# Will this change to a Trainium2 kernel pass its check?

The kernel runs 3 model parts in a row (bertb, ebf, cerebras) on the 8 cores of one Trainium2 chip. It is written with Tile and Bass and kept as a source tree under src/, which a build step joins into one file. The check builds it, runs it in the instruction-level simulator with the race detector on, and compares the outputs with a reference. The source before the change passes.

## The change

~~~diff
--- a/src/bertb/attention.py
+++ b/src/bertb/attention.py
@@ -1,6 +1,6 @@
 from src.bertb import qkv
 from src.bertb.config import HEADS, PARTS, T
-from src.common.attention import Group, Pipeline, Unit
+from src.common.attention_twice import Group, TwoPass
 from src.common.types import P
 def run(ctx):
     nc, mem = ctx.nc, ctx.mem
@@ -10,10 +10,9 @@
         mix = mem[f"b.mix{part}"]
         nc.gpsimd.memset(mix[64:, :, 1, :], 0.0)
         for head in range(HEADS):
-            units = [Unit(qT[:, head, start + i * P : start + (i + 1) * P], kT[:, head // 2, :]) for i in range(tiles)]
             base = head % 2 * 64
             out = mix[base : base + 64, :, head // 2, :].rearrange("p c (i u) -> p c i u", i=tiles)
-            groups.append(Group(units, [v[:, t, head, :] for t in range(T // P)], out, "(i c u) -> c i u", mix[:]))
-    pipe = Pipeline(ctx, "b", groups, qkv.values(ctx), P, T, ((0, 3), (3, 3)), 5, lambda u, c: ("dve", "act")[c])
-    pipe.run([qT[:], kT[:], v[:], ctx.consts.ident[:]])
+            values = [v[:, t, head, :] for t in range(T // P)]
+            groups.append(Group(qT[:, head, start : start + tiles * P], kT[:, head, :], 64 - base, values, out, "(i c u) -> c i u", mix[:]))
+    TwoPass(ctx, "b", groups, qkv.values(ctx), T).run([kT[:], v[:], ctx.consts.ident[:]], qT[:])
 
--- a/src/bertb/loads.py
+++ b/src/bertb/loads.py
@@ -11,13 +11,16 @@
             stream.load(tile, [(tile[:], part_rows(ctx, part).rearrange("(u h i) d -> h u i d", h=2, i=m)[h])])
             if h == 0 and part == "B":
                 weight(ctx, "b.wk", "bertb_w_k")
+                _columns(ctx)
+    for n in "qv":
+        weight(ctx, f"b.w{n}", f"bertb_w_{n}")
+    stream.load(mem["b.bv"], [repeated(mem["b.bv"], ins["bertb_b_v"])])
+def _columns(ctx):
+    ins = ctx.ins
     cols = ctx.share["b.cols"] = Columns(ctx, "b", {
         "q0": column(ins["bertb_b_q"][:P]), "q1": column(ins["bertb_b_q"][P:]),
         "k0": column(ins["bertb_b_k"][:P]), "k1": column(ins["bertb_b_k"][P:]), "up": spread(ins["bertb_b_up"])})
-    cols.load(ctx)
-    for n in "qv":
-        weight(ctx, f"b.w{n}", f"bertb_w_{n}")
-    stream.load(mem["b.bv"], [repeated(mem["b.bv"], ins["bertb_b_v"])])
+    ctx.stream.load(cols.raw, list(cols.loads()))
 def part_rows(ctx, part):
     x = ctx.ins["bertb_x"]
     return x[:A_TOKENS, :] if part == "A" else x[A_TOKENS:, :]
--- a/src/bertb/plan.py
+++ b/src/bertb/plan.py
@@ -11,12 +11,12 @@
         Buf("b.raw", (32,), "b.in", "b.qkv"),
         Buf("b.cols", (32,), "b.in", "b.up", F32),
         Buf("b.rows", (2, D), "b.in", "b.down", parts=1),
-        Buf("b.kT", (2, T), "b.qkv", "b.att"),
+        Buf("b.kT", (HEADS, T), "b.qkv", "b.att"),
         Buf("b.qT", (HEADS, T // 2), "b.qkv", "b.att"),
         Buf("b.v", (T // 128, HEADS, 128), "b.qkv", "b.att"),
-        *(Buf(f"b.p{i}", (T,), "b.att", "b.att") for i in range(4)),
         *(Buf(f"b.pT{i}", (T // 128, 384), "b.att", "b.att") for i in range(2)),
-        Buf("b.peak", (4,), "b.att", "b.att", F32),
+        Buf("b.part", (2, 3, 3), "b.att", "b.att", F32),
+        Buf("b.top", (2, 3), "b.att", "b.att"),
         *(Buf(f"b.{n}", (384,), "b.att", "b.att", F32, parts=64) for n in ("log", "inv")),
         Buf("b.wo", (8, D), "b.in", "b.mix"),
         Buf("b.wup", (KT, FF), "b.in", "b.up"),
--- a/src/bertb/qkv.py
+++ b/src/bertb/qkv.py
@@ -1,5 +1,5 @@
 import concourse.bass as bass
-from src.bertb.config import GROUP, KT, T
+from src.bertb.config import GROUP, HEADS, KT, T
 from src.common import evac
 from src.common.arena import Ring
 from src.common.attention import Values
@@ -10,9 +10,13 @@
 COLUMNS = ((0, "B", 0), (0, "A", 384), (1, "B", 640), (1, "A", 1024))
 HALF = T // 2
 def prepare(ctx):
-    ctx.nc.gpsimd.memset(ctx.mem["b.qT"][:], 0.0)
-    ctx.nc.gpsimd.memset(ctx.mem["b.kT"][64:, 1, :], 0.0)
-    ctx.nc.gpsimd.memset(ctx.mem["b.v"][:, :, :, 64:], 1.0)
+    nc, mem = ctx.nc, ctx.mem
+    nc.gpsimd.memset(mem["b.kT"][:], 0.0)
+    for head in range(HEADS):
+        row = 64 - head % 2 * 64
+        nc.gpsimd.memset(mem["b.kT"][row : row + 1, head, :], 1.0)
+    nc.gpsimd.memset(mem["b.qT"][:], 0.0)
+    nc.gpsimd.memset(mem["b.v"][:, :, :, 64:], 1.0)
 def run(ctx):
     mem, cols = ctx.mem, ctx.share["b.cols"]
     turns, acc = Ring(mem, (4, 5, 6, 7)), Ring(mem, (0, 1, 2, 3))
@@ -26,7 +30,9 @@
         n = tiles * P
         for slot, parts in ((0, P), (1, 64)):
             ps = _project(ctx, acc, "k", slot, parts, xT[:, :, start : start + n])
-            evac.add_bias(ctx.nc, "act", mem["b.kT"][:parts, slot, start : start + n], ps, cols.col(f"k{slot}", 0, parts))
+            for base in range(0, parts, 64):
+                out = mem["b.kT"][base : base + 64, 2 * slot + base // 64, start : start + n]
+                evac.add_bias(ctx.nc, "act", out, ps[base : base + 64], cols.col(f"k{slot}", 0, 64, base))
     own = HALF * (ctx.pid % 2)
     for start, n in ((384, 256), (0, 384)):
         for slot, parts in ((0, P), (1, 64)):
--- a/src/common/attention.py
+++ b/src/common/attention.py
@@ -1,7 +1,7 @@
 from dataclasses import dataclass
 from src.common import evac, softmax
 from src.common.matmul import accumulate, chunks
-from src.common.types import AF, ALU, BF16, P
+from src.common.types import BF16, P
 ENGINES = ("dve", "act")
 @dataclass
 class Unit:
@@ -167,10 +167,7 @@
     def _queue(self, engine):
         return self.nc.vector if engine == "dve" else self.nc.scalar
     def _value_copy(self, i):
-        out = self.values.out[i]
-        in_ = self._value_bank(i).rearrange("p t (h e) -> p t h e", h=out.shape[2])
-        self.nc.vector.wait_ge(self.sem["V"], i + 1)
-        self.nc.vector.tensor_tensor(out=out, in0=in_, in1=self.values.bias, op=ALU.add).then_inc(self.sem["B"], 1)
+        softmax.biased_values(self.nc, self.sem, i, self.values, self._value_bank(i))
     def _peak(self, u):
         nc, i = self.nc, u % 4
         nc.vector.wait_ge(self.sem["S"], u + 1)
@@ -195,19 +192,7 @@
             out = self.pT[g % 2][:, a : a + m, i * self.n : (i + 1) * self.n]
             evac.copy(self.nc, engine, out, self.t[:, :m, :]).then_inc(self.sem[engine], 1)
     def _invert(self, g):
-        nc, sem, width = self.nc, self.sem, len(self.groups[g].units) * self.n
-        nc.scalar.wait_ge(sem["A"], g + 1)
-        nc.scalar.activation(self.log[:64, :width], self.acc[64:, :width], AF.Ln).then_inc(sem["L"], 1)
-        nc.scalar.wait_ge(sem["L"], 2 * g + 1)
-        if g:
-            nc.scalar.wait_ge(sem["N"], g)
-        nc.scalar.activation(self.inv[:64, :width], self.log[:64, :width], AF.Exp, scale=-1.0).then_inc(sem["L"], 1)
+        softmax.invert_sums(self.nc, self.sem, g, self.acc, self.log, self.inv, len(self.groups[g].units) * self.n)
     def _normalize(self, g):
-        nc, group = self.nc, self.groups[g]
-        width = len(group.units) * self.n
-        nc.vector.wait_ge(self.sem["L"], 2 * g + 2)
-        left, right = group.order.split("->")
-        sizes = dict(zip(right.split(), group.out.shape[1:]))
-        in0, in1 = (ap[:64, :width].rearrange(f"p {left}-> p {right}", **sizes) for ap in (self.acc, self.inv))
-        nc.vector.tensor_tensor(out=group.out, in0=in0, in1=in1, op=ALU.mult).then_inc(self.sem["N"], 1)
+        softmax.scale_rows(self.nc, self.sem, g, self.groups[g], self.acc, self.inv, len(self.groups[g].units) * self.n)
 
--- /dev/null
+++ b/src/common/attention_twice.py
@@ -0,0 +1,187 @@
+from dataclasses import dataclass
+from src.common import softmax
+from src.common.matmul import accumulate, chunks
+from src.common.types import AF, ALU, AX, P
+@dataclass
+class Group:
+    q: object
+    k: object
+    row: int
+    v: list
+    out: object
+    order: str
+    tile: object
+    @property
+    def width(self):
+        return self.q.shape[1]
+    @property
+    def units(self):
+        return self.width // P
+class TwoPass:
+    RING = 3
+    SLOTS = ((3, 4), (5, 6))
+    def __init__(self, ctx, name, groups, values, keys):
+        self.ctx, self.nc, self.groups, self.values, self.keys = ctx, ctx.nc, groups, values, keys
+        mem, self.tiles = ctx.mem, keys // P
+        self.ring = [mem.bank(b, (P, 512)) for b in range(self.RING)]
+        self.slots = [mem.bank(a, (P, 1024)) for a, _ in self.SLOTS]
+        self.acc = mem.bank(7, (P, 512))
+        self.pT = [mem[f"{name}.pT{i}"] for i in range(2)]
+        self.part, self.top, self.log, self.inv = (mem[f"{name}.{n}"] for n in ("part", "top", "log", "inv"))
+        self.sem = {k: ctx.tc.alloc_semaphore(f"{name}_{k}") for k in "SMCXEALNVB"}
+        self.pieces = chunks(keys, 512)
+        self.entries = [e for g, x in enumerate(groups) for e in (*(("max", g, u, c) for u in range(x.units) for c in range(len(self.pieces))), ("row", g))]
+        self.entry = {e: n for n, e in enumerate(self.entries)}
+        self.steps = [(g, a, n) for g, x in enumerate(groups) for a, n in chunks(self.tiles, 1024 // (512 if x.width > 256 else 256))]
+        self.step = {(g, a): i for i, (g, a, _) in enumerate(self.steps)}
+    def run(self, reads, rows):
+        sem, groups = self.sem, len(self.groups)
+        done = {
+            (sem["S"], len(self.entries)): [*reads, self.top[:]], (sem["M"], len(self.entries)): [*(t[:] for t in self.ring), self.part[:]],
+            (sem["C"], groups): [], (sem["X"], len(self.steps)): [*reads, rows], (sem["E"], len(self.steps)): [t[:] for t in self.slots],
+            (sem["A"], groups): [*reads, *(t[:] for t in self.pT)], (sem["L"], 2 * groups): [self.log[:]],
+            (sem["N"], groups): [self.acc[:], self.inv[:]], (sem["V"], len(self.values.out)): self.values.reads,
+            (sem["B"], len(self.values.out)): self.values.reads}
+        for g, group in enumerate(self.groups):
+            done.setdefault((sem["N"], g + 1), []).append(group.tile)
+        with self.ctx.tc.tile_critical(name="attention_twice", done=done):
+            self._pe()
+            self._dve()
+            self._act()
+    def _first(self, g):
+        return [e for e in self.entries if e[1] == g and e[0] == "max"] if g < len(self.groups) else []
+    def _second_of(self, g):
+        return [s for s in self.steps if s[0] == g]
+    def _share(self, g):
+        return -(-len(self._first(g + 1)) // max(1, len(self._second_of(g)) - 1))
+    def _pe(self):
+        values = list(range(len(self.values.out)))
+        for n, e in enumerate(self._first(0)):
+            self._scores(e)
+            if n >= self.RING - 1 and values:
+                self._value(values.pop(0))
+        for i in values:
+            self._value(i)
+        self._row(0)
+        for g in range(len(self.groups)):
+            steps, ahead = self._second_of(g), self._first(g + 1)
+            share = self._share(g)
+            for i, (_, a, n) in enumerate(steps):
+                self._second(g, a, n)
+                for e in ahead[i * share : (i + 1) * share]:
+                    self._scores(e)
+                if i:
+                    self._product(*steps[i - 1])
+            if g + 1 < len(self.groups):
+                self._row(g + 1)
+            self._product(*steps[-1])
+    def _dve(self):
+        values = list(range(len(self.values.out)))
+        for n, e in enumerate(self._first(0)):
+            self._peak(e)
+            if n >= self.RING - 1 and values:
+                self._value_copy(values.pop(0))
+        self._combine(0)
+        for i in values:
+            self._value_copy(i)
+        self._row_copy(0)
+        for g in range(len(self.groups)):
+            ahead, share = self._first(g + 1), self._share(g)
+            for e in ahead[:share]:
+                self._peak(e)
+            if g:
+                self._normalize(g - 1)
+            for e in ahead[share:]:
+                self._peak(e)
+            if ahead:
+                self._combine(g + 1)
+                self._row_copy(g + 1)
+        self._normalize(len(self.groups) - 1)
+    def _act(self):
+        for g in range(len(self.groups)):
+            for i, s in enumerate(self._second_of(g)):
+                self._exp(*s)
+                if i == 0 and g:
+                    self._invert(g - 1)
+        self._invert(len(self.groups) - 1)
+    def _free(self, n):
+        if n >= self.RING:
+            self.nc.tensor.wait_ge(self.sem["M"], n - self.RING + 1)
+        return self.ring[n % self.RING]
+    def _scores(self, e):
+        _, g, u, c = e
+        n, (a, size), group = self.entry[e], self.pieces[c], self.groups[g]
+        out = self._free(n)[:, :size]
+        self.nc.tensor.matmul(out, lhsT=group.q[:, u * P : (u + 1) * P], rhs=group.k[:, a : a + size], start=True, stop=True).then_inc(self.sem["S"], 1)
+    def _peak(self, e):
+        _, g, u, c = e
+        n, size = self.entry[e], self.pieces[c][1]
+        self.nc.vector.wait_ge(self.sem["S"], n + 1)
+        out = self.part[:, g % 2, u, c : c + 1]
+        softmax.negative_peak(self.nc, out, self.ring[n % self.RING][:, :size]).then_inc(self.sem["M"], 1)
+    def _combine(self, g):
+        nc, units = self.nc, self.groups[g].units
+        nc.vector.wait_ge(self.sem["M"], self.entry["row", g])
+        nc.vector.tensor_reduce(out=self.top[:, g % 2, :units], in_=self.part[:, g % 2, :units, :], axis=AX.X, op=ALU.min).then_inc(self.sem["C"], 1)
+    def _row(self, g):
+        nc, group, n = self.nc, self.groups[g], self.entry["row", g]
+        out = self._free(n)
+        nc.tensor.wait_ge(self.sem["C"], g + 1)
+        for u in range(group.units):
+            mine = out[group.row : group.row + 1, u * P : (u + 1) * P]
+            last = nc.tensor.matmul(mine, lhsT=self.top[:, g % 2, u : u + 1], rhs=self.ctx.consts.ident[:], start=True, stop=True)
+        last.then_inc(self.sem["S"], 1)
+    def _row_copy(self, g):
+        nc, group, n = self.nc, self.groups[g], self.entry["row", g]
+        nc.vector.wait_ge(self.sem["S"], n + 1)
+        row = slice(group.row, group.row + 1)
+        nc.vector.tensor_copy(out=group.q[row, :], in_=self.ring[n % self.RING][row, : group.width]).then_inc(self.sem["M"], 1)
+    def _slot(self, g, a, n):
+        width = self.groups[g].width
+        part = 512 if width > 256 else 256
+        return self.slots[self.step[g, a] % 2][:, : n * part].rearrange("p (t w) -> p t w", w=part)[:, :, :width]
+    def _second(self, g, a, n):
+        nc, group, i = self.nc, self.groups[g], self.step[g, a]
+        if a == 0:
+            nc.tensor.wait_ge(self.sem["M"], self.entry["row", g] + 1)
+        if i >= 2:
+            nc.tensor.wait_ge(self.sem["E"], i - 1)
+        elif i == 0:
+            nc.tensor.wait_ge(self.sem["B"], len(self.values.out))
+        out = self._slot(g, a, n)
+        for t in range(n):
+            last = nc.tensor.matmul(out[:, t, :], lhsT=group.k[:, (a + t) * P : (a + t + 1) * P], rhs=group.q, start=True, stop=True)
+        last.then_inc(self.sem["X"], 1)
+    def _exp(self, g, a, n):
+        nc, i = self.nc, self.step[g, a]
+        nc.scalar.wait_ge(self.sem["X"], i + 1)
+        if a == 0 and g > 1:
+            nc.scalar.wait_ge(self.sem["A"], g - 1)
+        out = self.pT[g % 2][:, a : a + n, : self.groups[g].width]
+        nc.scalar.activation(out, self._slot(g, a, n), AF.Exp).then_inc(self.sem["E"], 1)
+    def _product(self, g, a, n):
+        nc, group = self.nc, self.groups[g]
+        nc.tensor.wait_ge(self.sem["E"], self.step[g, a] + 1)
+        if a == 0 and g:
+            nc.tensor.wait_ge(self.sem["N"], g)
+        for t in range(a, a + n):
+            last = nc.tensor.matmul(self.acc[:, : group.width], lhsT=group.v[t], rhs=self.pT[g % 2][:, t, : group.width], start=t == 0, stop=t == self.tiles - 1)
+        if a + n == self.tiles:
+            last.then_inc(self.sem["A"], 1)
+    def _invert(self, g):
+        softmax.invert_sums(self.nc, self.sem, g, self.acc, self.log, self.inv, self.groups[g].width)
+    def _normalize(self, g):
+        softmax.scale_rows(self.nc, self.sem, g, self.groups[g], self.acc, self.inv, self.groups[g].width)
+    def _value_bank(self, i):
+        _, tiles, heads, e = self.values.out[i].shape
+        bank = self.slots[i // 2 % 2][:, i % 2 * 512 : i % 2 * 512 + tiles * heads * e]
+        return bank.rearrange("p (t f) -> p t f", t=tiles)
+    def _value(self, i):
+        if i >= 4:
+            self.nc.tensor.wait_ge(self.sem["B"], i - 3)
+        for j, terms in enumerate(self.values.terms[i]):
+            last = accumulate(self.nc, self._value_bank(i)[:, j, :], terms)
+        last.then_inc(self.sem["V"], 1)
+    def _value_copy(self, i):
+        softmax.biased_values(self.nc, self.sem, i, self.values, self._value_bank(i))
+
--- a/src/common/params.py
+++ b/src/common/params.py
@@ -7,11 +7,14 @@
             self.at[key] = self.n
             self.n += v.shape[1] if len(v.shape) == 2 else v.shape[1] * v.shape[2]
         ctx.nc.gpsimd.memset(self.raw[:], 0.0)
-    def load(self, ctx):
+    def loads(self):
         for key, v in self.vectors.items():
             a, n = self.at[key], v.shape[1] if len(v.shape) == 2 else v.shape[1] * v.shape[2]
             out = self.raw[: v.shape[0], a : a + n]
-            ctx.nc.gpsimd.dma_start(out=out if len(v.shape) == 2 else out.rearrange("p (j m) -> p j m", m=v.shape[2]), in_=v)
+            yield (out if len(v.shape) == 2 else out.rearrange("p (j m) -> p j m", m=v.shape[2])), v
+    def load(self, ctx):
+        for out, in_ in self.loads():
+            ctx.nc.gpsimd.dma_start(out=out, in_=in_)
     def convert(self, ctx):
         ctx.nc.gpsimd.tensor_copy(out=self.cols[:, : self.n], in_=self.raw[:, : self.n])
     def col(self, key, m=0, parts=P, base=0):
--- a/src/common/softmax.py
+++ b/src/common/softmax.py
@@ -10,4 +10,22 @@
     return nc.vector.tensor_reduce(out=peak, in_=s, axis=AX.X, op=ALU.max, negate=True)
 def exp_rows(nc, p, s, peak, total=None):
     return nc.scalar.activation(p, s, AF.Exp, bias=peak, scale=1.0, accum_out=total)
+def biased_values(nc, sem, i, values, bank):
+    out = values.out[i]
+    nc.vector.wait_ge(sem["V"], i + 1)
+    in_ = bank.rearrange("p t (h e) -> p t h e", h=out.shape[2])
+    nc.vector.tensor_tensor(out=out, in0=in_, in1=values.bias, op=ALU.add).then_inc(sem["B"], 1)
+def invert_sums(nc, sem, g, acc, log, inv, width):
+    nc.scalar.wait_ge(sem["A"], g + 1)
+    nc.scalar.activation(log[:64, :width], acc[64:, :width], AF.Ln).then_inc(sem["L"], 1)
+    nc.scalar.wait_ge(sem["L"], 2 * g + 1)
+    if g:
+        nc.scalar.wait_ge(sem["N"], g)
+    nc.scalar.activation(inv[:64, :width], log[:64, :width], AF.Exp, scale=-1.0).then_inc(sem["L"], 1)
+def scale_rows(nc, sem, g, group, acc, inv, width):
+    nc.vector.wait_ge(sem["L"], 2 * g + 2)
+    left, right = group.order.split("->")
+    sizes = dict(zip(right.split(), group.out.shape[1:]))
+    in0, in1 = (ap[:64, :width].rearrange(f"p {left}-> p {right}", **sizes) for ap in (acc, inv))
+    nc.vector.tensor_tensor(out=group.out, in0=in0, in1=in1, op=ALU.mult).then_inc(sem["N"], 1)
 
~~~

## Review

The change replaces the bertb Pipeline by a two-pass softmax with a ones row in b.kT and a peak row in b.qT. The first question is what memory b.kT and b.qT are given in the plan, and with what lifetimes.

~~~text
$ cat -n src/bertb/plan.py | sed -n '1,60p'
1	from src.bertb.config import A, A_TOKENS, B, B_TOKENS, D, FF, GROUP, HEADS, KT, T
2	from src.common.arena import Buf
3	from src.common.types import F32
4	STAGES = ("b.in", "b.qkv", "b.att", "b.mix", "b.up", "b.down")
5	def buffers():
6	    out = [
7	        *(Buf(f"b.x{part}{half}", (m // 2, D), "b.in", "b.qkv") for half in range(2) for part, m in GROUP.items()),
8	        Buf("b.xT", (KT, T), "b.in", "b.att"),
9	        *(Buf(f"b.w{n}", (KT, HEADS * 64), "b.in", "b.att") for n in "qkv"),
10	        Buf("b.bv", (HEADS * 64,), "b.in", "b.att"),
11	        Buf("b.raw", (32,), "b.in", "b.qkv"),
12	        Buf("b.cols", (32,), "b.in", "b.up", F32),
13	        Buf("b.rows", (2, D), "b.in", "b.down", parts=1),
14	        Buf("b.kT", (2, T), "b.qkv", "b.att"),
15	        Buf("b.qT", (HEADS, T // 2), "b.qkv", "b.att"),
16	        Buf("b.v", (T // 128, HEADS, 128), "b.qkv", "b.att"),
17	        *(Buf(f"b.p{i}", (T,), "b.att", "b.att") for i in range(4)),
18	        *(Buf(f"b.pT{i}", (T // 128, 384), "b.att", "b.att") for i in range(2)),
19	        Buf("b.peak", (4,), "b.att", "b.att", F32),
20	        *(Buf(f"b.{n}", (384,), "b.att", "b.att", F32, parts=64) for n in ("log", "inv")),
21	        Buf("b.wo", (8, D), "b.in", "b.mix"),
22	        Buf("b.wup", (KT, FF), "b.in", "b.up"),
23	        Buf("b.wdown", (FF // 128, D), "b.in", "b.down"),
24	        Buf("b.hid", (FF // 128, A + B), "b.up", "b.down"),
25	        Buf("b.x1T", (KT, A + B), "b.mix", "b.up"),
26	        *(Buf(f"b.{n}", (D,), "b.in", "b.mix", parts=B) for n in ("ga", "ba")),
27	        *(Buf(f"b.{n}", (D,), "b.in", "b.down", parts=B) for n in ("gm", "bm")),
28	    ]
29	    for part, tokens, own in (("A", A_TOKENS, A), ("B", B_TOKENS, B)):
30	        out += [
31	            Buf(f"b.mix{part}", (8, 2, own // 2), "b.att", "b.mix"),
32	            Buf(f"b.got{part}", (2, 8, own // 2), "b.att", "b.mix"),
33	            Buf(f"b.own{part}", (D,), "b.in", "b.mix", parts=own),
34	            Buf(f"b.r{part}", (D,), "b.mix", "b.down", F32, parts=own),
35	            Buf(f"b.h{part}", (D,), "b.mix", "b.up", parts=own),
36	            Buf(f"b.y{part}", (D,), "b.down", "e.merge", parts=own),
37	            Buf(f"b.small{part}", (16,), "b.mix", "b.down", F32, parts=own),
38	        ]
39	    return out
~~~

The plan gives b.kT, b.qT and b.v the span b.qkv to b.att, and b.raw the span b.in to b.qkv. The next question is how the arena places a Buf and checks capacity.

~~~text
$ cat -n src/common/arena.py | sed -n '1,80p'
1	from dataclasses import dataclass
2	from random import Random
3	from src.common.types import BF16, F32, P, size_of
4	SBUF_BYTES = 212_800
5	BANK_BYTES = 2048
6	TRIES = 400
7	BANKS = 8
8	@dataclass(frozen=True)
9	class Buf:
10	    name: str
11	    free: tuple
12	    first: str
13	    last: str
14	    dtype: object = BF16
15	    parts: int = P
16	    @property
17	    def nbytes(self):
18	        n = size_of(self.dtype)
19	        for f in self.free:
20	            n *= f
21	        return -(-n // 32) * 32
22	def assign(bufs, stages):
23	    at = {s: i for i, s in enumerate(stages)}
24	    spans = {b.name: (at[b.first], at[b.last]) for b in bufs}
25	    assert len(spans) == len(bufs) and all(a <= b for a, b in spans.values())
26	    order, dice, worst = sorted(bufs, key=lambda b: (-b.nbytes, b.name)), Random(1), None
27	    for _ in range(TRIES):
28	        offsets, worst = _place(order, spans)
29	        if worst is None:
30	            return offsets
31	        order.remove(worst)
32	        order.insert(dice.randrange(max(1, len(order) // 2)), worst)
33	    raise AssertionError(f"arena: {worst.name} ({worst.nbytes} B) does not fit in {worst.first}..{worst.last}")
34	def _place(order, spans):
35	    placed, offsets = [], {}
36	    for b in order:
37	        first, last = spans[b.name]
38	        spot = 0
39	        for low, high, a, z in sorted(placed):
40	            if a <= last and first <= z:
41	                if spot + b.nbytes <= low:
42	                    break
43	                spot = max(spot, high)
44	        if spot + b.nbytes > SBUF_BYTES:
45	            return None, b
46	        placed.append((spot, spot + b.nbytes, first, last))
47	        offsets[b.name] = spot
48	    return offsets, None
49	class Arena:
50	    def __init__(self, tc, stack, bufs, stages):
51	        self.offsets = assign(bufs, stages)
52	        self.bufs = {b.name: b for b in bufs}
53	        self.sbuf = stack.enter_context(tc.sbuf_pool(name="arena", bufs=1))
54	        self.psum = stack.enter_context(tc.psum_pool(name="banks", bufs=1))
55	        self.tiles, self.count = {}, 0
56	    def __getitem__(self, name):
57	        if name not in self.tiles:
58	            b = self.bufs[name]
59	            self.tiles[name] = self.sbuf.tile([b.parts, *b.free], b.dtype, name=name.replace(".", "_"), offset=self.offsets[name])
60	        return self.tiles[name]
61	    def fresh(self, name):
62	        self.tiles.pop(name, None)
63	        return self[name]
64	    def bank(self, first, shape, dtype=F32):
65	        self.count += 1
66	        return self.psum.tile(list(shape), dtype, name=f"bank{first}_{self.count}", offset=first * BANK_BYTES)
67	class Ring:
68	    def __init__(self, arena, slots):
69	        self.arena, self.slots, self.turn = arena, list(slots), 0
70	    def next(self, *shape, dtype=F32):
71	        slot = self.slots[self.turn % len(self.slots)]
72	        self.turn += 1
73	        return self.arena.fresh(slot) if isinstance(slot, str) else self.arena.bank(slot, shape, dtype)
~~~

Arena placement is by stage span, largest buffers first, with a buffer that does not fit put back at a random place in the first half of the order, against 212800 bytes, and a tile is created at first use. Open hazards: b.kT grows to HEADS by T, the columns move in the stream, the tile_critical done map, PSUM banks, semaphores. Question: in which order do the stages run?

~~~text
$ cat -n src/schedule.py | sed -n '1,80p'
1	from contextlib import ExitStack
2	from src.bertb import attention as b_att, ffn as b_ffn, loads as b_loads, output as b_out, plan as b_plan, proj as b_proj, qkv as b_qkv
3	from src.cerebras import attention as c_att, ffn as c_ffn, loads as c_loads, norm as c_norm, pick as c_pick, plan as c_plan, proj as c_proj, qkv as c_qkv
4	from src.common import consts, norms
5	from src.common.arena import Arena
6	from src.common.context import Ctx
7	from src.common.order import stage
8	from src.common.stream import Stream
9	from src.ebf import attention as e_att, consts as e_consts, ffn as e_ffn, loads as e_loads, local as e_local, merge as e_merge, norm as e_norm, plan as e_plan, qkv as e_qkv
10	STAGES = (*b_plan.STAGES, *e_plan.STAGES, *c_plan.STAGES)
11	def buffers():
12	    return [*consts.buffers(STAGES[0], STAGES[-1]), *b_plan.buffers(), *e_plan.buffers(), *c_plan.buffers()]
13	def run(tc, ins, outs):
14	    with ExitStack() as stack:
15	        mem = Arena(tc, stack, buffers(), STAGES)
16	        ctx = Ctx(tc, {k: v[:] for k, v in ins.items()}, [o[:] for o in outs], mem, tc.nc.partition_id())
17	        ctx.stream = Stream(ctx)
18	        ctx.consts = consts.Consts(ctx)
19	        bert(ctx)
20	        ebf(ctx)
21	        cerebras(ctx)
22	def bert(ctx):
23	    b_loads.first(ctx)
24	    b_qkv.prepare(ctx)
25	    b_loads.second(ctx)
26	    e_loads.vectors(ctx)
27	    c_loads.vectors(ctx)
28	    b_loads.third(ctx)
29	    ctx.share["b.cols"].convert(ctx)
30	    norms.tables(ctx)
31	    b_qkv.run(ctx)
32	    e_loads.w_in(ctx, 1)
33	    stage(ctx)
34	    b_att.run(ctx)
35	    stage(ctx)
36	    for part in "AB":
37	        b_proj.send(ctx, part)
38	    for name in ("e.cols", "t.cols", "c.cols"):
39	        ctx.share[name].convert(ctx)
40	    e_consts.early(ctx)
41	    b_proj.run(ctx, "A")
42	    landed = b_proj.run(ctx, "B")
43	    e_loads.w_in(ctx, 0, landed)
44	    e_loads.attention(ctx, landed)
45	    norms.tables(ctx, b_ffn.up(ctx))
46	    e_consts.diagonals(ctx)
47	    e_loads.output(ctx, None)
48	    b_ffn.down(ctx, "B")
49	    e_norm.gather(ctx, ctx.mem["b.yB"])
50	    b_ffn.down(ctx, "A")
51	    stage(ctx)
52	def ebf(ctx):
53	    e_norm.own_window(ctx)
54	    landed = e_norm.edges(ctx)
55	    e_qkv.prepare(ctx)
56	    e_loads.merge(ctx, landed)
57	    e_norm.all_tokens(ctx)
58	    e_local.expand(ctx, 1)
59	    e_local.center(ctx)
60	    last = e_local.expand(ctx, 0)
61	    for part in "BA":
62	        b_out.send(ctx, part, landed)
63	    e_loads.ffn(ctx, last)
64	    norms.tables(ctx, last)
65	    e_local.normalize(ctx)
66	    e_qkv.run(ctx)
67	    for part in "BA":
68	        b_out.store(ctx, part)
69	    stage(ctx)
70	    e_att.run(ctx)
71	    stage(ctx)
72	    e_att.send(ctx)
73	    e_local.convolve(ctx)
74	    e_local.project(ctx)
75	    landed = e_merge.attention_output(ctx)
76	    c_loads.first(ctx, landed)
77	    c_loads.second(ctx, landed)
78	    c_att.mask(ctx)
79	    c_pick.make(ctx)
80	    e_merge.run(ctx, ctx.mem["b.yB"])
~~~

The question for this look is what the load method of the stream does with a tile and a list of pairs, and on which queue it issues them.

~~~text
$ cat -n src/common/stream.py | sed -n '1,22p'
1	from src.common.order import depend
2	RING = 12
3	class Stream:
4	    def __init__(self, ctx):
5	        self.ctx, self.turn, self.last = ctx, 0, None
6	        self.sems = [ctx.tc.alloc_semaphore(f"stream{i}") for i in range(RING)]
7	    def load(self, tile, pieces, after=None):
8	        tc, queue = self.ctx.tc, self.ctx.nc.sync
9	        sem = self.sems[self.turn % RING]
10	        self.turn += 1
11	        with tc.tile_critical(name=f"load{self.turn}", done={(sem, 16 * len(pieces)): [tile[:]]}):
12	            section = tc.active_crit_inst
13	            if self.last is not None:
14	                depend(self.ctx, section, self.last, sync=False)
15	            if after is not None:
16	                depend(self.ctx, section, after.ins, sync=True)
17	            self.last = section
18	            for out, in_ in pieces:
19	                queue.dma_start(out=out, in_=in_).then_inc(sem, 16)
20	    def run(self, loads, after=None):
21	        for tile, pieces in loads:
22	            self.load(tile, pieces, after)
~~~

Program order in src/schedule.py and the stream were shown; each load uses one of 12 semaphores with a done count of 16 per piece. The question for this look is how the raw columns are cleared, loaded and converted, and how the col method cuts its partition range.

~~~text
$ cat -n src/common/params.py | sed -n '1,23p'
1	from src.common.types import P
2	class Columns:
3	    def __init__(self, ctx, prefix, vectors):
4	        self.raw, self.cols, self.at, self.n = ctx.mem[prefix + ".raw"], ctx.mem[prefix + ".cols"], {}, 0
5	        self.vectors = vectors
6	        for key, v in vectors.items():
7	            self.at[key] = self.n
8	            self.n += v.shape[1] if len(v.shape) == 2 else v.shape[1] * v.shape[2]
9	        ctx.nc.gpsimd.memset(self.raw[:], 0.0)
10	    def load(self, ctx):
11	        for key, v in self.vectors.items():
12	            a, n = self.at[key], v.shape[1] if len(v.shape) == 2 else v.shape[1] * v.shape[2]
13	            out = self.raw[: v.shape[0], a : a + n]
14	            ctx.nc.gpsimd.dma_start(out=out if len(v.shape) == 2 else out.rearrange("p (j m) -> p j m", m=v.shape[2]), in_=v)
15	    def convert(self, ctx):
16	        ctx.nc.gpsimd.tensor_copy(out=self.cols[:, : self.n], in_=self.raw[:, : self.n])
17	    def col(self, key, m=0, parts=P, base=0):
18	        c = self.at[key] + m
19	        return self.cols[base : base + parts, c : c + 1]
20	    def block(self, key, n):
21	        return self.cols[:, self.at[key] : self.at[key] + n]
22	def repeated(tile, vector):
23	    return tile[:], vector.partition_broadcast(tile.shape[0])
~~~

The question for this look is how q and k are projected into their tiles, and which rows of b.qT are written.

~~~text
$ cat -n src/bertb/qkv.py | sed -n '1,48p'
1	import concourse.bass as bass
2	from src.bertb.config import GROUP, KT, T
3	from src.common import evac
4	from src.common.arena import Ring
5	from src.common.attention import Values
6	from src.common.matmul import accumulate
7	from src.common.transpose import to_features
8	from src.common.types import P
9	from src.common.views import broadcast
10	COLUMNS = ((0, "B", 0), (0, "A", 384), (1, "B", 640), (1, "A", 1024))
11	HALF = T // 2
12	def prepare(ctx):
13	    ctx.nc.gpsimd.memset(ctx.mem["b.qT"][:], 0.0)
14	    ctx.nc.gpsimd.memset(ctx.mem["b.kT"][64:, 1, :], 0.0)
15	    ctx.nc.gpsimd.memset(ctx.mem["b.v"][:, :, :, 64:], 1.0)
16	def run(ctx):
17	    mem, cols = ctx.mem, ctx.share["b.cols"]
18	    turns, acc = Ring(mem, (4, 5, 6, 7)), Ring(mem, (0, 1, 2, 3))
19	    xT, count = mem["b.xT"], 0
20	    for half, part, start in COLUMNS:
21	        tiles = GROUP[part] // 2
22	        for i in range(tiles):
23	            a = start + i * P
24	            to_features(ctx, turns, mem[f"b.x{part}{half}"][:, i, :], xT[:, :, a : a + P], ("dve", "act")[count % 2])
25	            count += 1
26	        n = tiles * P
27	        for slot, parts in ((0, P), (1, 64)):
28	            ps = _project(ctx, acc, "k", slot, parts, xT[:, :, start : start + n])
29	            evac.add_bias(ctx.nc, "act", mem["b.kT"][:parts, slot, start : start + n], ps, cols.col(f"k{slot}", 0, parts))
30	    own = HALF * (ctx.pid % 2)
31	    for start, n in ((384, 256), (0, 384)):
32	        for slot, parts in ((0, P), (1, 64)):
33	            ps = _project(ctx, acc, "q", slot, parts, xT[:, :, bass.ds(own + start, n)])
34	            for base in range(0, parts, 64):
35	                out = mem["b.qT"][base : base + 64, 2 * slot + base // 64, start : start + n]
36	                evac.add_bias(ctx.nc, "dve", out, ps[base : base + 64], cols.col(f"q{slot}", 0, 64, base), 0.125)
37	def _project(ctx, acc, name, slot, parts, x):
38	    w, n = ctx.mem[f"b.w{name}"], x.shape[2]
39	    ps = acc.next(P, 384)[:parts, :n]
40	    accumulate(ctx.nc, ps, ((w[:, k, slot * P : slot * P + parts], x[:, k, :]) for k in range(KT)))
41	    return ps
42	def values(ctx):
43	    mem = ctx.mem
44	    tile = lambda t: [(mem["b.xT"][:, k, t * P : (t + 1) * P], mem["b.wv"][:, k, :]) for k in range(KT)]
45	    v, bias = mem["b.v"], mem["b.bv"][:].rearrange("p (h e) -> p h e", e=64)
46	    pairs = range(0, T // P, 2)
47	    out = [v[:, t : t + 2, :, :64] for t in pairs]
48	    return Values([[tile(t), tile(t + 1)] for t in pairs], out, broadcast(bias, 1, 2), [mem["b.xT"][:], mem["b.wv"][:], mem["b.bv"][:]])
~~~

The question for this look is what the old Pipeline did with banks, semaphores and the done map, for comparison with the new class.

~~~text
$ cat -n src/common/attention.py | sed -n '1,80p'
1	from dataclasses import dataclass
2	from src.common import evac, softmax
3	from src.common.matmul import accumulate, chunks
4	from src.common.types import AF, ALU, BF16, P
5	ENGINES = ("dve", "act")
6	@dataclass
7	class Unit:
8	    q: object
9	    k: object
10	    extra: tuple = None
11	@dataclass
12	class Group:
13	    units: list
14	    v: list
15	    out: object
16	    order: str
17	    tile: object
18	@dataclass
19	class Values:
20	    terms: list
21	    out: list
22	    bias: object
23	    reads: list
24	class Pipeline:
25	    def __init__(self, ctx, name, groups, values, n, keys, slots, step, copier):
26	        self.ctx, self.nc, self.name, self.groups, self.values = ctx, ctx.nc, name, groups, values
27	        self.n, self.keys, self.copier = n, keys, copier
28	        self.units = [u for g in groups for u in g.units]
29	        self.starts = [sum(len(x.units) for x in groups[:g]) for g in range(len(groups) + 1)]
30	        self.pieces = chunks(keys // P, step)
31	        mem = ctx.mem
32	        self.s = [mem.bank(b, (n, width * 512)) for b, width in slots]
33	        self.turned, self.acc = mem.bank(6, (P, 512)), mem.bank(7, (P, 512))
34	        self.t = self.turned[:].bitcast(BF16)[:, : step * n].rearrange("p (j n) -> p j n", n=n)
35	        self.p = [mem[f"{name}.p{i}"] for i in range(4)]
36	        self.pT = [mem[f"{name}.pT{i}"] for i in range(2)]
37	        self.peak, self.log, self.inv = mem[f"{name}.peak"], mem[f"{name}.log"], mem[f"{name}.inv"]
38	        kinds = ("S", "M", "E", "T", "A", "L", "N", "V", "B", *ENGINES)
39	        self.sem = {k: ctx.tc.alloc_semaphore(f"{name}_{k}") for k in kinds}
40	        self.plan = self._products()
41	        self.copied = {}
42	        count = dict.fromkeys(ENGINES, 0)
43	        for u in range(len(self.units)):
44	            for c in range(len(self.pieces)):
45	                e = self._copier(u, c)
46	                count[e] += 1
47	                self.copied[u, c] = (e, count[e])
48	        self.count = count
49	    def run(self, reads):
50	        units, groups, sem, fills = len(self.units), len(self.groups), self.sem, len(self.values.out)
51	        done = {
52	            (sem["S"], units): reads, (sem["M"], units): [], (sem["E"], units): [self.peak[:], *(t[:] for t in self.s)],
53	            (sem["T"], units * len(self.pieces)): [t[:] for t in self.p], (sem["A"], groups): [*reads, *(t[:] for t in self.pT)],
54	            (sem["L"], 2 * groups): [self.log[:]], (sem["N"], groups): [self.acc[:], self.inv[:]],
55	            (sem["V"], fills): self.values.reads, (sem["B"], fills): self.values.reads}
56	        for e in ENGINES:
57	            done[sem[e], self.count[e]] = [self.turned[:]]
58	        for g, group in enumerate(self.groups):
59	            done.setdefault((sem["N"], g + 1), []).append(group.tile)
60	        with self.ctx.tc.tile_critical(name=f"{self.name}_attention", done=done):
61	            self._pe()
62	            self._dve()
63	            self._act()
64	    def _pe(self):
65	        ahead, count, pairs = len(self.s), len(self.units), len(self.values.out)
66	        half = (pairs + 1) // 2
67	        for u in range(ahead):
68	            self._scores(u)
69	        for i in range(half):
70	            self._value(i)
71	        self._scores(ahead)
72	        for i in range(half, pairs):
73	            self._value(i)
74	        for u in range(count):
75	            for c in range(len(self.pieces)):
76	                self._transposes(u, c)
77	                if c == 0 and u + ahead + 1 < count:
78	                    self._scores(u + ahead + 1)
79	            for piece in self.plan.get(u, ()):
80	                self._product(*piece)
~~~

The question for this look is which values of the bertb config fix T, HEADS, GROUP and D.

~~~text
$ cat -n src/bertb/config.py | sed -n '1,13p'
1	T, D, FF = 1280, 768, 3072
2	HEADS, HD = 3, 64
3	KT = D // 128
4	A_TOKENS, B_TOKENS = 512, 768
5	A, B = 64, 96
6	GROUP = {"A": 4, "B": 6}
7	PARTS = (("A", 384, 2), ("B", 0, 3))
8	SHARD = ("core_a", "core_b")
9	def shard_spec():
10	    by_head = (None, SHARD)
11	    spec = {f"bertb_w_{n}": by_head for n in "qkv"}
12	    spec |= {f"bertb_b_{n}": (SHARD,) for n in "qkv"}
13	    return spec
~~~

The question for this look is the group starts and tile counts in the unchanged bertb attention.

~~~text
$ cat -n src/bertb/attention.py | sed -n '1,18p'
1	from src.bertb import qkv
2	from src.bertb.config import HEADS, PARTS, T
3	from src.common.attention import Group, Pipeline, Unit
4	from src.common.types import P
5	def run(ctx):
6	    nc, mem = ctx.nc, ctx.mem
7	    qT, kT, v = mem["b.qT"], mem["b.kT"], mem["b.v"]
8	    groups = []
9	    for part, start, tiles in PARTS:
10	        mix = mem[f"b.mix{part}"]
11	        nc.gpsimd.memset(mix[64:, :, 1, :], 0.0)
12	        for head in range(HEADS):
13	            units = [Unit(qT[:, head, start + i * P : start + (i + 1) * P], kT[:, head // 2, :]) for i in range(tiles)]
14	            base = head % 2 * 64
15	            out = mix[base : base + 64, :, head // 2, :].rearrange("p c (i u) -> p c i u", i=tiles)
16	            groups.append(Group(units, [v[:, t, head, :] for t in range(T // P)], out, "(i c u) -> c i u", mix[:]))
17	    pipe = Pipeline(ctx, "b", groups, qkv.values(ctx), P, T, ((0, 3), (3, 3)), 5, lambda u, c: ("dve", "act")[c])
18	    pipe.run([qT[:], kT[:], v[:], ctx.consts.ident[:]])
~~~

The question for this look is what the helper functions chunks and accumulate do, by their definitions and bodies.

~~~text
$ grep -rnE . src/common/matmul.py
1:def accumulate(nc, out, terms):
2:    terms = list(terms)
3:    for i, (lhsT, rhs) in enumerate(terms):
4:        last = nc.tensor.matmul(out, lhsT=lhsT, rhs=rhs, start=i == 0, stop=i == len(terms) - 1)
5:    return last
6:def chunks(n, step):
7:    return [(a, min(step, n - a)) for a in range(0, n, step)]
~~~

Config gives T 1280, HEADS 3, PARTS A then B, so entries per group are 2 or 3 units times 3 pieces, plus one row. Question: which arguments does negative_peak take, and does src/common/softmax.py import AX and ALU from types?

~~~text
$ cat -n src/common/softmax.py | sed -n '1,12p'
1	from src.common.matmul import chunks
2	from src.common.types import AF, ALU, AX
3	def scores(nc, s, q, k, keys, extra=None):
4	    for a, n in chunks(keys, 512):
5	        last = nc.tensor.matmul(s[:, a : a + n], lhsT=q, rhs=k[:, a : a + n], start=True, stop=extra is None)
6	        if extra is not None:
7	            last = nc.tensor.matmul(s[:, a : a + n], lhsT=extra[0], rhs=extra[1][:, a : a + n], start=False, stop=True)
8	    return last
9	def negative_peak(nc, peak, s):
10	    return nc.vector.tensor_reduce(out=peak, in_=s, axis=AX.X, op=ALU.max, negate=True)
11	def exp_rows(nc, p, s, peak, total=None):
12	    return nc.scalar.activation(p, s, AF.Exp, bias=peak, scale=1.0, accum_out=total)
~~~

The question for this look is how the old class ordered log, inv, acc and pT, so that the moved helpers can be compared with it.

~~~text
$ cat -n src/common/attention.py | sed -n '165,212p'
165	    def _copier(self, u, c):
166	        return "dve" if self._ended(u - 1, len(self.units)) else self.copier(u, c)
167	    def _queue(self, engine):
168	        return self.nc.vector if engine == "dve" else self.nc.scalar
169	    def _value_copy(self, i):
170	        out = self.values.out[i]
171	        in_ = self._value_bank(i).rearrange("p t (h e) -> p t h e", h=out.shape[2])
172	        self.nc.vector.wait_ge(self.sem["V"], i + 1)
173	        self.nc.vector.tensor_tensor(out=out, in0=in_, in1=self.values.bias, op=ALU.add).then_inc(self.sem["B"], 1)
174	    def _peak(self, u):
175	        nc, i = self.nc, u % 4
176	        nc.vector.wait_ge(self.sem["S"], u + 1)
177	        softmax.negative_peak(nc, self.peak[: self.n, i : i + 1], self.s[u % len(self.s)][:, : self.keys]).then_inc(self.sem["M"], 1)
178	    def _exp(self, u):
179	        nc, i = self.nc, u % 4
180	        nc.scalar.wait_ge(self.sem["M"], u + 1)
181	        if u >= len(self.p):
182	            nc.scalar.wait_ge(self.sem["T"], (u - len(self.p) + 1) * len(self.pieces))
183	        s, n = self.s[u % len(self.s)], self.n
184	        softmax.exp_rows(nc, self.p[u % len(self.p)][:], s[:, : self.keys], self.peak[:n, i : i + 1]).then_inc(self.sem["E"], 1)
185	    def _copies(self, u, engine):
186	        queue = self._queue(engine)
187	        g = max(g for g in range(len(self.groups)) if self.starts[g] <= u)
188	        i = u - self.starts[g]
189	        for c, (a, m) in enumerate(self.pieces):
190	            if self._copier(u, c) != engine:
191	                continue
192	            if g > 1:
193	                queue.wait_ge(self.sem["A"], g - 1)
194	            queue.wait_ge(self.sem["T"], u * len(self.pieces) + c + 1)
195	            out = self.pT[g % 2][:, a : a + m, i * self.n : (i + 1) * self.n]
196	            evac.copy(self.nc, engine, out, self.t[:, :m, :]).then_inc(self.sem[engine], 1)
197	    def _invert(self, g):
198	        nc, sem, width = self.nc, self.sem, len(self.groups[g].units) * self.n
199	        nc.scalar.wait_ge(sem["A"], g + 1)
200	        nc.scalar.activation(self.log[:64, :width], self.acc[64:, :width], AF.Ln).then_inc(sem["L"], 1)
201	        nc.scalar.wait_ge(sem["L"], 2 * g + 1)
202	        if g:
203	            nc.scalar.wait_ge(sem["N"], g)
204	        nc.scalar.activation(self.inv[:64, :width], self.log[:64, :width], AF.Exp, scale=-1.0).then_inc(sem["L"], 1)
205	    def _normalize(self, g):
206	        nc, group = self.nc, self.groups[g]
207	        width = len(group.units) * self.n
208	        nc.vector.wait_ge(self.sem["L"], 2 * g + 2)
209	        left, right = group.order.split("->")
210	        sizes = dict(zip(right.split(), group.out.shape[1:]))
211	        in0, in1 = (ap[:64, :width].rearrange(f"p {left}-> p {right}", **sizes) for ap in (self.acc, self.inv))
212	        nc.vector.tensor_tensor(out=group.out, in0=in0, in1=in1, op=ALU.mult).then_inc(self.sem["N"], 1)
~~~

The softmax helpers have equal waits before and after the move. Open: exact arena offsets and the one-column matmul at partition 64. Does the changed kernel pass?

## Verdict

1. The change puts the negated peaks into a spare row of b.qT against a ones row in b.kT, recomputes transposed scores, and moves the b.cols loads to the sync queue.
2. Ring banks 0 to 2: Pipeline's waits guarded the old banks; _free now waits M >= n-2, and PE and DVE follow the same entry order. Slots 3 to 6: _second waits for E >= i-1 and first for all 5 B increments. Bank 7: _product waits N >= g.
3. b.pT: _exp waits A >= g-1. b.inv: N >= g. b.top: DVE passes row_copy(g), S >= n+1, before combine(g+2). The spare row of b.qT is written after S of the row entry, and _second reads it after M.
4. Blocking: normalize(g-1) needs invert(g-1), which needs the last product of g-1, issued before second(g, 0). With 3 and 5 steps, share covers every entry; no cycle appears.
5. Counts: S and M reach 3*7 + 3*10 = 51, C 6, X and E 3*3 + 3*5 = 24, L 12, N and A 6, V and B 5, as done lists.
6. Values: b.kT is zero outside head rows and the ones row; the BF16 peak cancels between numerator and sum.
7. Arena: b.kT grows 2560 B while four b.p tiles, 10240 B, go. The exact placement stays open, likely fine, as does the one-column matmul at partition 64. The heaviest risk is a missed wait; none was found.

Forecast: passes.

## The check

~~~text
tile_stack_bertb_ebf_cerebras.py: 45 modules, 1687 lines
Relative error of output 0 in the simulator: 2.595e-03
Relative error of output 1 in the simulator: 4.676e-03
Relative error of output 2 in the simulator: 5.336e-03
1 passed
~~~

## What the pass rests on

The check passed with relative errors of 2.6e-3 to 5.3e-3, so step 7's open points did not fail this run. Question: does the race detector report b.qT once the PE no longer waits for the row of peaks?

The wait for M at the first step of _second orders the DVE write of the negated peaks into the spare row of b.qT before the PE reads group.q as rhs. For group 0 the other wait, B >= 5, covers value copies that _dve issues before _row_copy(0), and row_copy itself waits for the S of the row product just ahead of _second on PE. Without the M wait nothing orders the write and the read, so the race detector should stop the run.

~~~diff
--- a/src/common/attention_twice.py
+++ b/src/common/attention_twice.py
@@ -142,8 +142,6 @@
         return self.slots[self.step[g, a] % 2][:, : n * part].rearrange("p (t w) -> p t w", w=part)[:, :, :width]
     def _second(self, g, a, n):
         nc, group, i = self.nc, self.groups[g], self.step[g, a]
-        if a == 0:
-            nc.tensor.wait_ge(self.sem["M"], self.entry["row", g] + 1)
         if i >= 2:
             nc.tensor.wait_ge(self.sem["E"], i - 1)
         elif i == 0:
~~~

Data race: the build should succeed, and in the simulator a RaceCondition should name b_qT, between the DVE tensor_copy of _row_copy and the PE matmul of _second, likely in group 0.

~~~text
tile_stack_bertb_ebf_cerebras.py: 45 modules, 1685 lines
E   concourse.bass_interp.WorkerRaceCondition: Worker process crashed during simulation: 1 (exit code 1), 2 (exit code 1), 3 (exit code 1), 4 (exit code 1), 5 (exit code 1), 6 (exit code 1), 7 (exit code 1), 8 (exit code 1)
E   Worker 1 raised bass_rust.RaceCondition: Single-core race (core 0)
E   WRITE(b_qT_174) without proper synchronization with prior op READ(b_qT_174) which is PE instruction #334, but this WRITE is only synchronized with PE instructions through #332.
E   Prior Instruction I-582 :  PE Matmult out=[dt.float32@bank3_26_495_set+256:[[1024, 128], [1, 256]]] in=[dt.bfloat16@b_qT_174_set+384:[[1920, 128], [1, 256]], dt.bfloat16@b_kT_169_set+128:[[3840, 128], [1, 128]]] start_tensor_calc=True stop_tensor_calc=True tile_size=(128, 128) tile_position=(0, 0)  layer=timed_kernel
E   Current Instruction I-878 : DVE TensorCopy wait:S[b_S]>=7 out=[dt.bfloat16@b_qT_174_set+123264:[[1920, 1], [1, 256]]] in=[dt.float32@bank0_23_492_set+32768:[[512, 1], [1, 256]]]  update:S[b_M]++1 layer=timed_kernel
E   Prior READ AP: PhysicalAccessPattern(ap=[[1920, 128], [1, 256]], offset=384, dtype=dt.bfloat16, dynamic_ap_info=None, memref='b_qT_174', memsetref='b_qT_174_set', shape_register=None, bass_ap=None)
E   Current WRITE AP: PhysicalAccessPattern(ap=[[1920, 1], [1, 256]], offset=123264, dtype=dt.bfloat16, dynamic_ap_info=None, memref='b_qT_174', memsetref='b_qT_174_set', shape_register=None, bass_ap=None)
E   Shadow view of prior READ:389
E   Shadow view of current WRITE:395
E   Prior Instruction Traceback:
E     File "test_sim_stack_bertb_ebf_cerebras.py", line 1161, in test_tile_stack_bertb_ebf_cerebras
E       _rtest()
E     File "test_sim_stack_bertb_ebf_cerebras.py", line 867, in test_tile_stack_bertb_ebf_cerebras
E       _ret = tile_stack_bertb_ebf_cerebras_kernel(tc, ins, outs)
E     File "src/main.py:8, in tile_stack_bertb_ebf_cerebras_kernel
E       schedule__run(tc, ins, outs)
E     File "src/schedule.py:19, in schedule__run
E       schedule__bert(ctx)
E     File "src/schedule.py:34, in schedule__bert
E       bertb_attention__run(ctx)
E     File "src/bertb/attention.py:17, in bertb_attention__run
E       common_attention_twice__TwoPass(ctx, "b", groups, bertb_qkv__values(ctx), bertb_config__T).run([kT[:], v[:], ctx.consts.ident[:]], qT[:])
E     File "src/common/attention_twice.py:48, in run
E       self._pe()
E     File "src/common/attention_twice.py:70, in _pe
E       self._second(g, a, n)
E     File "src/common/attention_twice.py:151, in _second
E       last = nc.tensor.matmul(out[:, t, :], lhsT=group.k[:, (a + t) * common_types__P : (a + t + 1) * common_types__P], rhs=group.q, start=True, stop=True)
E   Current Instruction Traceback:
E     File "test_sim_stack_bertb_ebf_cerebras.py", line 1161, in test_tile_stack_bertb_ebf_cerebras
E       _rtest()
E     File "test_sim_stack_bertb_ebf_cerebras.py", line 867, in test_tile_stack_bertb_ebf_cerebras
E       _ret = tile_stack_bertb_ebf_cerebras_kernel(tc, ins, outs)
E     File "src/main.py:8, in tile_stack_bertb_ebf_cerebras_kernel
E       schedule__run(tc, ins, outs)
E     File "src/schedule.py:19, in schedule__run
E       schedule__bert(ctx)
E     File "src/schedule.py:34, in schedule__bert
E       bertb_attention__run(ctx)
E     File "src/bertb/attention.py:17, in bertb_attention__run
...
E     File "src/common/attention_twice.py:138, in _row_copy
E       nc.vector.tensor_copy(out=group.q[row, :], in_=self.ring[n % self.RING][row, : group.width]).then_inc(self.sem["M"], 1)
E   caused by RuntimeError: in instruction I-878: OpDebugInfo(OpDebugInfoData { op_name: None, tensorizer_id: None, filename: Some("tile_stack_bertb_ebf_cerebras.py"), lineno: Some(329), bass_funcname: Some("common_attention_twice__TwoPass._row_copy"), kernel_name: Some("test_tile_stack_bertb_ebf_cerebras:timed_kernel"), 
E   (The other workers' errors are in this exception's `raised`, and on stderr.)
1 failed
~~~

## Why

In src/common/attention_twice.py, _row_copy on DVE writes the negated peaks into a spare row of b.qT and raises b_M; at the first step of each group, _second makes the PE wait for that count before it reads group.q. With the wait the check passed. With it removed, the race detector raised RaceCondition on b_qT: the TensorCopy of _row_copy, waiting for b_S at 7, was not ordered with a matmul of _second that had read the tile. That bears out this one wait; the runs do not isolate the other waits, the arena placement or the moved b.cols loads. To carry away: the versions that passed wait on M between the DVE write of the peaks and their use (_exp in Pipeline, _second in TwoPass), and TwoPass without that wait raced.

Read before the verdict: src/bertb/plan.py:1-60, src/common/arena.py:1-80, src/schedule.py:1-80, src/common/stream.py:1-22, src/common/params.py:1-23, src/bertb/qkv.py:1-48, src/common/attention.py:1-80, src/bertb/config.py:1-13, src/bertb/attention.py:1-18, src/common/softmax.py:1-12, src/common/attention.py:165-212.
